# Will this change to a Trainium2 kernel pass its check?

The kernel runs 3 model parts in a row (olmo, olmoed, whisper) on the 8 cores of one Trainium2 chip. It is written with Tile and Bass and kept as a source tree under src/, which a build step joins into one file. The check builds it, runs it in the instruction-level simulator with the race detector on, and compares the outputs with a reference. The source before the change passes.

## The change

~~~diff
--- a/src/common/arena.py
+++ b/src/common/arena.py
@@ -35,18 +35,20 @@
     def __init__(self, arena, index, banks, stream, credits):
         self.arena, self.tc, self.nc, self.consts = arena, arena.tc, arena.nc, arena.consts
         self.index, self.banks, self.axis = index, dict(zip("UV", banks)), AXIS_X
-        self.stream, self.credits, self.line = stream, credits, arena.line
+        self.stream, self.credits = stream, credits
     def sb(self, name, shape, dtype=BF16):
         return self.arena.sb(f"{name}.{self.index}", shape, dtype)
     def bank(self, which, shape, dtype=F32):
         return self.arena.bank(self.banks[which], shape, dtype)
-    def close(self, i=0):
-        part = self.line.exchange.parts[i]
-        self.line.exchange.close(i)
-        for name, tile in part.items():
-            if name in self.credits:
-                probe = self.arena.sb("probe", [1, 1], F32)
-                self.stream.allow(self.credits[name], self.nc.gpsimd.tensor_copy(probe[:], first(tile)))
+    @property
+    def phase(self):
+        return self.arena.line.phase
+    def close(self, name):
+        tile = self.phase[name]
+        self.phase.close(name)
+        if name in self.credits:
+            probe = self.arena.sb("probe", [1, 1], F32)
+            self.stream.allow(self.credits[name], self.nc.gpsimd.tensor_copy(probe[:], first(tile)))
 def first(tile):
     ap = tile[:1]
     while len(ap.shape) > 2:
--- a/src/common/exchange.py
+++ b/src/common/exchange.py
@@ -2,31 +2,28 @@
 ROWS = "R p f -> S p R f"
 ON_ROWS = "R p f -> S (R p) f"
 SPREAD = "R t S c -> S t R c"
-class Exchange:
+class Phase:
     def __init__(self, tc, parts):
-        self.parts, self.incs, self.left = parts, [0] * len(parts), len(parts)
-        outs = [t[:] for part in parts for t in part.values()]
+        self.parts, self.incs, self.left = parts, dict.fromkeys(parts, 0), set(parts)
+        outs = [t[:] for tiles in parts.values() for t in tiles]
         self.context = tc.collective(replica_groups=GROUPS, shared_outs=outs, sems=len(parts))
         self.handle = self.context.__enter__()
+        self.sems = dict(zip(parts, self.handle.sems))
     def __getitem__(self, name):
-        return next(part[name] for part in self.parts if name in part)
-    def _send(self, name, out, mine, **pattern):
-        i = next(i for i, part in enumerate(self.parts) if name in part)
-        self.incs[i] += self.handle.remote_dma_broadcast_einops(out, mine, remote_sem=self.handle.sems[i], **pattern)
-    def gather(self, name, mine, pattern):
-        self._send(name, self[name][:], mine, repeat=pattern)
+        return self.parts[name][0]
+    def gather(self, name, mine, pattern, i=0):
+        self.incs[name] += self.handle.remote_dma_broadcast_einops(self.parts[name][i][:], mine, remote_sem=self.sems[name], repeat=pattern)
     def spread(self, name, mine, pattern, rows):
-        self._send(name, self[name][:rows], mine, rearrange=pattern)
-    def close(self, i=0):
-        self.handle.wait_inc(self.handle.sems[i], self.incs[i], acquire=[t[:] for t in self.parts[i].values()])
-        self.left -= 1
+        self.incs[name] += self.handle.remote_dma_broadcast_einops(self[name][:rows], mine, remote_sem=self.sems[name], rearrange=pattern)
+    def close(self, name):
+        self.handle.wait_inc(self.sems[name], self.incs[name], acquire=[t[:] for t in self.parts[name]])
+        self.left.remove(name)
         if not self.left:
             self.context.__exit__(None, None, None)
 class Line:
     def __init__(self, tc):
-        self.tc, self.exchange = tc, None
-    def expect(self, *parts):
-        assert self.exchange is None or not self.exchange.left, "the last exchange is still open"
-        self.exchange = Exchange(self.tc, parts)
-        return self.exchange
+        self.tc, self.phase = tc, None
+    def open(self, parts):
+        assert self.phase is None or not self.phase.left, f"still open: {self.phase.left}"
+        self.phase = Phase(self.tc, parts)
 
--- a/src/common/heads.py
+++ b/src/common/heads.py
@@ -15,6 +15,8 @@
     for k in range(16):
         nc.tensor.matmul(bank[:], hT[:, k, :], w[k], start=k == 0, stop=k == 15)
     w.done()
+def parts(lane, pages):
+    return [[lane.sb("ss_all", [CORES * 2 * len(pages), P], F32)]] + [[lane.arena.sb(p, [P, CORES, 2 * P])] for p in pages]
 class Heads:
     def __init__(self, lane, cfg, tables, kT, values):
         self.lane, self.cfg, self.tables, self.kT, self.values = lane, cfg, tables, kT, values
@@ -45,16 +47,15 @@
         nc.tensor.matmul(rows[:], self.ss[:], c.ident32[:], start=True, stop=True)
         mine = lane.sb("ss_rows", [2 * n, P], F32)
         nc.scalar.copy(mine[:], rows[:])
-        x = lane.line.exchange
-        x.gather("ss", mine[:], ON_ROWS)
-        lane.close()
+        x, ss = lane.phase, self.names[0]
+        x.gather(ss, mine[:], ON_ROWS)
+        lane.close(ss)
         qT = self.turn("qT", [self.rot[g][:, h, :] for g in range(n) for h in range(2)])
         self.qT = lane.sb("qT", [P, 2 * n, P])
         nc.vector.tensor_copy(self.qT[:], qT[:])
         yield 500, self.cfg.gap
         total = self.bank("row", [P, 2 * n])
-        nc.tensor.matmul(total[:], x["ss"][:], c.pick[2 * n][:], start=True, stop=True)
-        lane.line.expect(*({f"mix{g}": lane.arena.sb(p, [P, CORES, 2 * P])} for g, p in enumerate(self.mix_pages)))
+        nc.tensor.matmul(total[:], x[ss][:], c.pick[2 * n][:], start=True, stop=True)
         f, self.scales = lane.sb("factors", [P, 2 * n], F32), lane.sb("scales", [P, 2, n], F32)
         inverse_root(lane, f[:], total[:], 2048, self.cfg.eps)
         if self.r is not None:
@@ -108,10 +109,10 @@
         nc.scalar.activation(recip[:], sums[:], ACT.Ln)
         nc.scalar.activation(recip[:], recip[:], ACT.Exp, scale=-1.0)
         nc.vector.tensor_tensor(mixT[:], mix[:], recip[:], op=ALU.mult)
-        x = lane.line.exchange
-        x.gather(f"mix{g}", mixT[:].rearrange("p h t -> p (h t)"), ROWS)
-        lane.close(g)
-        return x[f"mix{g}"][:].rearrange("p r (h t) -> p (r h) t", h=2)
+        x, name = lane.phase, self.names[1 + g]
+        x.gather(name, mixT[:].rearrange("p h t -> p (h t)"), ROWS)
+        lane.close(name)
+        return x[name][:].rearrange("p r (h t) -> p (r h) t", h=2)
     def out_project(self, g, heads, wo):
         y = self.bank(f"y{g}", [P, 2, P])
         for m in range(2):
@@ -119,9 +120,8 @@
                 self.nc.tensor.matmul(y[:, m, :], wo[k][:, m * P : (m + 1) * P], heads[:, k, :], start=k == 0, stop=k == 15)
         wo.done()
         return y
-    def run(self, x, w, mix_pages, r=None, before=None):
-        self.mix_pages, n = mix_pages, 2 * self.n
-        self.lane.line.expect({"ss": self.lane.sb("ss_all", [CORES * n, P], F32)})
+    def run(self, x, w, names, r=None, before=None):
+        self.names = names
         yield from self.project(x, w, r, before)
         yield from self.norm_factors()
         yield from self.weigh()
--- a/src/common/layout.py
+++ b/src/common/layout.py
@@ -2,7 +2,7 @@
 SLOT_BYTES = 8192
 SLOTS = 16
 FIXED = [("ident", 256), ("mask", 256), ("ones", 256), ("ones32", 512), ("ident32", 512), ("scalars", 32), ("probe", 32), ("pick_2", 32), ("pick_4", 32)]
-FIXED += [("vec_1", 128), ("vec_2", 352), ("mem_kT", 4608), ("mem_v", 3840)]
+FIXED += [("vec_1", 128), ("vec_2", 352), ("mem_kT", 4608), ("mem_v", 3840), ("sums_x", 768)]
 FIXED += [(f"{k}_{i}", 1024) for i in range(3) for k in ("cos_table", "sin_table")]
 FIXED += [("kT_1", 1024), ("kT_2", 512)] + [(f"values_{i}", 512) for i in range(3)] + [("own", 1024), ("own_out", 512), ("gates", 32)]
 ROT = [("rot_0", 1024), ("rot_1", 1024), ("qT", 1024)]
@@ -28,23 +28,23 @@
 ]
 SMALL = [
     [("ss_all", 512), ("rows_0", 512), ("rows_1", 512), ("ss", 32), ("factors", 32), ("scales", 32), ("top", 32), ("r", 32), ("factor", 32)],
-    [("rows_0", 512), ("all_sums", 768), ("top", 32), ("merge_top", 96), ("merge_sum", 96), ("merge_w", 160), ("merge_s", 160), ("merge_r", 96)],
+    [("rows_0", 512), ("top", 32), ("merge_top", 96), ("merge_sum", 96), ("merge_w", 160), ("merge_s", 160), ("merge_r", 96)],
 ]
 GLU = [("clamped", 1024), ("sig", 1024), ("pre", 1024), ("hid", 512), ("hidT_0", 512), ("hidT_1", 512)]
 PAGES = [
-    ["x_nat_0", "mix_all_0", "rs_out_0", "mix_all_2", "rs_out_2", "nat_2", "rs_out_3"],
-    ["x_nat_1", "mix_all_1", "rs_out_1", "nat_0"],
-    ["y_all_0", "rs_in_0", "h_all_2"],
-    ["y_all_1", "rs_in_1", "nat_1"],
-    ["y2_all_0", "rs_in_2"],
-    ["y2_all_1", "out_all"],
+    ["x_nat_0", "mix_all_0", "rs_in_0", "rs_out_2", "nat_2", "rs_out_3"],
+    ["x_nat_1", "mix_all_1", "y2_all_0", "rs_in_2"],
+    ["y_all_0", "mix_all_2", "nat_0"],
+    ["y_all_1", "h_all_2"],
+    ["rs_in_1", "nat_1"],
+    ["y2_all_1"],
     [["xT_1"]],
     [],
-    ["hT_2", "x4T"],
+    ["rs_out_0", "hT_2", "rs_out_1", "x4T"],
 ]
 OVER_PAGES = {
-    1: [("mix_all_3", 4608), ("x_all_3", 3072), ("ln_t", 1920), ("ln_h", 1920), ("partials", 5440)],
-    6: [("bias_v", 640), ("q_self", 960), ("q_cross", 960), ("own_3", 768), ("rs_in_3", 4096)],
+    1: [("mix_all_3", 4608), ("x_all_c", 3072), ("x_all_m", 3072), ("partials", 5440), ("sums_c", 768), ("sums_m", 768)],
+    6: [("bias_v", 640), ("q_self", 960), ("q_cross", 960), ("own_3", 768), ("ln_t", 1920), ("ln_h", 1920)],
     8: [("cos_raw", 384), ("sin_raw", 384), ("gain_rows", 2048), ("vec_rows_1", 256), ("vec_rows_2", 256), ("bias_cv", 640)],
 }
 def build_plan():
--- a/src/common/norms.py
+++ b/src/common/norms.py
@@ -14,19 +14,20 @@
     row = lane.sb(f"row_{tile}", [1, P], F32)
     nc.scalar.copy(row[:], total[:])
     return row
-def own_part(lane, page, tile=0):
-    return {f"own{tile}": lane.arena.sb(page, [P, CORES, 2 * P]), f"rows{tile}": lane.sb(f"rows_{tile}", [CORES, P], F32)}
-def send_own(lane, own, squares, tile=0):
-    x = lane.line.exchange
-    x.gather(f"own{tile}", own[:].rearrange("p m t -> p (m t)"), ROWS)
-    x.gather(f"rows{tile}", square_row(lane, squares, tile)[:], ON_ROWS)
-    lane.close(tile)
-    return x[f"own{tile}"][:].rearrange("p r (m t) -> p (r m) t", m=2), x[f"rows{tile}"]
-def send_scaled(lane, y, gain, tile=0):
+def own_part(lane, page, row):
+    return [lane.arena.sb(page, [P, CORES, 2 * P]), lane.sb(f"rows_{row}", [CORES, P], F32)]
+def send_own(lane, name, own, squares, tile=0):
+    x = lane.phase
+    x.gather(name, own[:].rearrange("p m t -> p (m t)"), ROWS)
+    x.gather(name, square_row(lane, squares, tile)[:], ON_ROWS, 1)
+    lane.close(name)
+    every, rows = x.parts[name]
+    return every[:].rearrange("p r (m t) -> p (r m) t", m=2), rows
+def send_scaled(lane, name, y, gain, tile=0):
     yg = lane.sb(f"yg_{tile}", [P, 2, P])
     for m in range(2):
         lane.nc.vector.tensor_scalar(yg[:, m, :], y[:, m, :], gain[:, m : m + 1], None, op0=ALU.mult)
-    return send_own(lane, yg, y[:], tile)
+    return send_own(lane, name, yg, y[:], tile)
 def add_normed(lane, every, rows, eps, x):
     nc = lane.nc
     total = lane.bank("V", [P, P])
--- a/src/common/reduce.py
+++ b/src/common/reduce.py
@@ -1,14 +1,15 @@
 from src.common.consts import CORES, P
 from src.common.exchange import SPREAD
-def send_partials(lane, accs, mine, page, tokens=P):
-    nc = lane.nc
-    x = lane.line.expect({"partials": lane.arena.sb(page, [P, CORES, 256])})
+def partials_part(arena, page):
+    return [arena.sb(page, [P, CORES, 256])]
+def send_partials(lane, name, accs, mine, tokens=P):
+    nc, x = lane.nc, lane.phase
     flat = mine[:].rearrange("t s c -> t (s c)")
     for n, acc in enumerate(accs):
         (nc.vector.tensor_copy if n % 2 else nc.scalar.copy)(flat[:tokens, n * 512 : n * 512 + acc.shape[1]], acc[:tokens])
-    x.spread("partials", mine[:tokens], SPREAD, tokens)
-    lane.close()
-    return x["partials"]
+    x.spread(name, mine[:tokens], SPREAD, tokens)
+    lane.close(name)
+    return x[name]
 def sum_received(lane, every, tokens=P):
     y = lane.bank("U", [P, 2, tokens])
     for m in range(2):
--- a/src/olmo/config.py
+++ b/src/olmo/config.py
@@ -10,6 +10,6 @@
 GAP_FEED = 600
 GAP_SEND, GAP_SETTLE = 8500, 8500
 CREDIT = 16
-CREDITS = {"own0": 9}
-SETTLE_CREDITS = {"partials": 2, "own0": 4}
+CREDITS = {"y_0": 9}
+SETTLE_CREDITS = {"sum_0": 2, "y2_0": 4}
 
--- a/src/olmo/stages.py
+++ b/src/olmo/stages.py
@@ -1,9 +1,9 @@
 from src.common.consts import CORES, P
 from src.common.glu import glu
-from src.common.heads import Heads
+from src.common.heads import Heads, parts
 from src.common.norms import add_normed, own_part, send_scaled
 from src.common.order import chain
-from src.common.reduce import send_partials, sum_received
+from src.common.reduce import partials_part, send_partials, sum_received
 from src.common.transpose import to_channels, to_natural
 from src.olmo import config
 def load_x(arena, w, g):
@@ -16,16 +16,19 @@
         self.x = arena.sb("xT_1", [P, 16, 2 * P])
     def tile(self, g):
         return self.x[:, :, g * P : (g + 1) * P]
+    def parts(self):
+        lane = self.lane
+        heads = parts(lane, ("mix_all_0", "mix_all_1"))
+        return dict(zip(("ss", "mix_0", "mix_1"), heads)) | {f"y_{g}": own_part(lane, f"y_all_{g}", g) for g in range(2)}
     def attend(self, nats, w, tables, values, aside):
         arena, lane, gain = self.arena, self.lane, "olmo_g_a2"
         turn = lambda g: to_channels(arena, config.TURN_BANKS, nats[g], self.tile(g))
         yield from turn(0)
         heads = Heads(lane, config.HEADS, tables, arena.sb("kT_1", [P, 2, 2 * P]), values)
-        mixes = yield from heads.run(self.x, w, ("mix_all_0", "mix_all_1"), before=lambda g: g and chain(turn(1), aside))
-        lane.line.expect(own_part(lane, "y_all_0", 0), own_part(lane, "y_all_1", 1))
+        mixes = yield from heads.run(self.x, w, ("ss", "mix_0", "mix_1"), before=lambda g: g and chain(turn(1), aside))
         sent = []
         for g in range(2):
-            sent.append(send_scaled(lane, heads.out_project(g, mixes[g], w["o"]), self.vec[gain], g))
+            sent.append(send_scaled(lane, f"y_{g}", heads.out_project(g, mixes[g], w["o"]), self.vec[gain], g))
             yield 3500, config.GAP_OUT * g
         self.second = sent[1]
         add_normed(lane, *sent[0], config.EPS, self.tile(0))
@@ -39,13 +42,14 @@
     def feed(self, blocks, gap):
         self.accs = []
         yield from glu(self.arena, self.x, [lambda b=b: b for b in blocks], self.accs, gap=gap)
+    def parts(self, lane):
+        g = self.g
+        return {f"sum_{g}": partials_part(self.arena, f"rs_in_{g}"), f"y2_{g}": own_part(lane, f"y2_all_{g}", 0)}
     def send(self, lane):
-        self.received = send_partials(lane, self.accs, self.arena.sb(f"rs_out_{self.g}", [P, CORES, 256]), f"rs_in_{self.g}")
+        self.received = send_partials(lane, f"sum_{self.g}", self.accs, self.arena.sb(f"rs_out_{self.g}", [P, CORES, 256]))
         yield 0, config.GAP_SEND
     def settle(self, lane):
-        y = sum_received(lane, self.received)
-        lane.line.expect(own_part(lane, f"y2_all_{self.g}"))
-        sent = send_scaled(lane, y, self.vec["olmo_g_m2"])
+        sent = send_scaled(lane, f"y2_{self.g}", sum_received(lane, self.received), self.vec["olmo_g_m2"])
         yield 1800, config.GAP_SETTLE
         add_normed(lane, *sent, config.EPS, self.x)
         yield 300, 1000
--- a/src/olmoed/config.py
+++ b/src/olmoed/config.py
@@ -5,7 +5,7 @@
 LANE_BANKS = (6, 7)
 EXPERTS = 4
 GAP_SEND = 4000
-CREDITS = {"ss": 3, "mix0": 2, "own0": 26, "partials": 0}
+CREDITS = {"ss_2": 3, "mix_2": 2, "h": 26, "sum_2": 0}
 GAP = 300
 WAIT = 2700
 
--- a/src/olmoed/stages.py
+++ b/src/olmoed/stages.py
@@ -1,9 +1,9 @@
 import concourse.bass as bass
 from src.common.consts import ACT, ALU, CORES, F32, P
 from src.common.glu import glu
-from src.common.heads import Heads
+from src.common.heads import Heads, parts
 from src.common.norms import inverse_root, own_part, send_own
-from src.common.reduce import send_partials, sum_received
+from src.common.reduce import partials_part, send_partials, sum_received
 from src.olmoed import config, plan
 def scaled_input(arena, x, gain):
     h = arena.sb("hT_2", [P, 16, P])
@@ -33,19 +33,23 @@
         self.arena, self.lane, self.vec = arena, lane, vec
         self.weights = plan.attention_weights(stream, w)
         self.blocks = plan.expert_blocks(stream, w, config.EXPERTS)
+    def parts(self):
+        lane = self.lane
+        return dict(zip(("ss_2", "mix_2"), parts(lane, ("mix_all_2",)))) | {"h": own_part(lane, "h_all_2", 1)}
+    def late_parts(self):
+        return {"sum_2": partials_part(self.arena, "rs_in_2")}
     def attend(self, x, table, values, pid):
         arena, lane, nc, vec = self.arena, self.lane, self.lane.nc, self.vec
         h, kT = scaled_input(arena, x, vec["olmoed_g_a"]), arena.sb("kT_2", [P, 2, P])
         heads = Heads(lane, config.HEADS, [lambda: table], kT, values)
-        (mix,) = yield from heads.run(h, self.weights, ("mix_all_2",), input_factor(lane, x))
-        lane.line.expect(own_part(lane, "h_all_2"))
+        (mix,) = yield from heads.run(h, self.weights, ("ss_2", "mix_2"), input_factor(lane, x))
         y = heads.out_project(0, mix, self.weights["o"])
         self.own = own = arena.sb("own", [P, 2, P], F32)
         nc.vector.tensor_tensor(own[:], x[:, bass.ds(pid * 2, 2), :], y[:], op=ALU.add)
         h = lane.sb("yg_0", [P, 2, P])
         for m in range(2):
             nc.vector.tensor_scalar(h[:, m, :], own[:, m, :], vec["olmoed_g_m"][:, m : m + 1], None, op0=ALU.mult)
-        self.h, self.rows = send_own(lane, h, own[:])
+        self.h, self.rows = send_own(lane, "h", h, own[:])
         yield 3500, config.GAP_SEND
     def experts(self, gates):
         arena, lane = self.arena, self.lane
@@ -56,7 +60,7 @@
         yield from glu(arena, self.h, self.blocks, self.accs, r, lambda u: factor[:, u // 2 : u // 2 + 1], gap=config.GAP)
     def send(self):
         lane = self.lane
-        self.received = send_partials(lane, self.accs, self.arena.sb("rs_out_2", [P, CORES, 256]), "rs_in_2")
+        self.received = send_partials(lane, "sum_2", self.accs, self.arena.sb("rs_out_2", [P, CORES, 256]))
         yield 0, 3500
     def settle(self):
         y = sum_received(self.lane, self.received)
--- a/src/schedule.py
+++ b/src/schedule.py
@@ -52,17 +52,27 @@
             made.append(table(2))
             yield 300, 0
         first = olmo.Layer(arena, lane(0, olmo_config.LANE_BANKS, olmo_config.CREDITS), vec)
+        line = arena.line
+        line.open(first.parts())
         side = weave(first.attend(x_nat, weights, [lambda: table(0), lambda: table(1)], values[:2], aside()), memory.fill())
         a, b = (olmo.TokenTile(first, g) for g in range(2))
+        def open_next():
+            line.open(a.parts(lanes[0]) | block.parts() | b.parts(lanes[1]))
+            yield 300, 0
         lanes = [lane(i, olmo_config.SETTLE_BANKS, c) for i, c in enumerate((olmo_config.SETTLE_CREDITS, {}))]
-        finish(weave(a.feed(blocks, olmo_config.GAP_FEED), chain(first.attend_second(), side or ())))
+        lanes = [lane(i, olmo_config.SETTLE_BANKS, c) for i, c in enumerate((olmo_config.SETTLE_CREDITS, {}))]
+        feed = a.feed(blocks, olmo_config.GAP_FEED)
+        finish(weave(feed, chain(first.attend_second(), open_next(), side or ())))
         side = weave(chain(a.send(lanes[0]), a.settle(lanes[0])), b.feed(blocks, 0))
         finish(weave(block.attend(a.x, made[0], values[2:], pid), side))
         pause = lambda: iter([(olmoed_config.WAIT, 0)])
         stores = [olmo.store(arena, t, g, outs[0], (6, 7)) for g, t in enumerate((a, b))]
         last = whisper.Block(arena, lane(1, whisper_config.BANKS, whisper_config.CREDITS), stream, w3, vec3)
         last.load()
-        side = chain(b.send(lanes[1]), pause(), b.settle(lanes[1]), *stores)
+        def open_last():
+            line.open(block.late_parts() | last.first_parts())
+            yield 300, 0
+        side = chain(b.send(lanes[1]), pause(), b.settle(lanes[1]), open_last(), *stores)
         finish(weave(block.experts(gates), side))
         whisper_plan.add_vectors(vec3, w3, whisper_plan.own_columns(nc.sync))
         vec3.load(nc.sync)
@@ -73,6 +83,7 @@
         nat = arena.sb("nat_2", [P, 2048])
         warm = warmth(arena, 5, made[0][0][:].rearrange("p h a e -> p (h a e)"))
         weave(last.enter(mine), warm)
+        line.open(last.parts())
         side = chain(to_natural(arena, (4,), last.input, nat), warm)
         weave(last.attend(), side)
         nc.scalar.dma_start(out=outs[1], in_=nat[:])
--- a/src/whisper/block.py
+++ b/src/whisper/block.py
@@ -1,11 +1,11 @@
 from src.common.consts import F32, P
 from src.whisper import config as c
 from src.whisper import plan
-from src.whisper.cross import cross_attention, expect_partials, merge
-from src.whisper.ffn import feed, finish, split_own
-from src.whisper.norm import expect_own, layer_norm, send_own
+from src.whisper.cross import cross_attention, merge, merge_part
+from src.whisper.ffn import feed, finish, parts, split_own
+from src.whisper.norm import layer_norm, own_part, send_own
 from src.whisper.project import accumulate, add_own
-from src.whisper.selfattn import expect_heads, project_heads, self_attention
+from src.whisper.selfattn import heads_part, project_heads, self_attention
 class Block:
     def __init__(self, arena, lane, stream, w, vec):
         self.arena, self.lane, self.nc, self.stream, self.w = arena, lane, arena.nc, stream, w
@@ -15,6 +15,7 @@
         at = plan.own_columns(self.nc.sync)
         self.wt = {k: s.k_tiles(w[f"w_{k}"]) for k in ("q", "k", "v")}
         self.wt["o"] = plan.self_out(s, w["w_o"], at)
+        self.slot = s.scratch([P, 16, 256])
         self.wt["cq"] = s.k_tiles(w["w_cq"])
         self.wt["co"] = plan.cross_out(s, w["w_co"], at)
         self.wt |= {k: s.k_tiles(w[f"w_{k}"]) for k in ("up", "down")}
@@ -25,46 +26,46 @@
         nc.sync.dma_start(out=self.bias_v[:], in_=self.w["b_v"].partition_broadcast(P))
         for q in (self.q_self, self.q_cross):
             nc.gpsimd.memset(q[:], 0.0)
-    def send(self, x):
-        x, self.sums = send_own(self.lane, x)
+    def first_parts(self):
+        return {"x": own_part(self.lane, "x4T", P, "sums_x")}
+    def parts(self):
+        arena, out = self.arena, {"heads": heads_part(self.arena), "merge": merge_part(self.arena)}
+        return out | {k: own_part(self.lane, f"x_all_{k}", c.T, f"sums_{k}") for k in ("c", "m")} | parts(self.slot[0])
+    def send(self, name, x):
+        x, self.sums = send_own(self.lane, name, x)
         self.x = x[:, : c.KT, : c.T]
         return x
-    def send_own(self):
+    def send_own(self, name):
         x = self.lane.sb("x", [P, 2, c.T])
         self.nc.vector.tensor_copy(x[:], self.own[:])
-        self.send(x)
+        self.send(name, x)
     def enter(self, mine):
-        expect_own(self.lane, "x4T", P)
-        self.input = self.send(mine)
+        self.input = self.send("x", mine)
         self.own = self.arena.sb("own_3", [P, 2, c.T], F32)
         self.nc.vector.tensor_copy(self.own[:], mine[:, :, : c.T])
         yield 300, 3000
     def attend(self):
         lane, nc, v = self.lane, self.nc, self.vec
-        expect_heads(lane)
         h = layer_norm(lane, self.x, self.sums, v("g_a"), v("b_a"))
         yield 300, 2400
         heads = yield from self_attention(lane, h, self.wt, {"q": v("b_q"), "k": v("b_k")}, self.bias_v, self.q_self, (0, 1, 2, 3, 7))
         y = yield from project_heads(lane, heads, self.wt["o"])
-        expect_own(lane, "x_all_3", c.T)
         for k in ("q", "k", "v"):
             self.wt[k].done()
         add_own(nc, self.own, y, v("b_o"))
-        self.send_own()
+        self.send_own("c")
         yield 1500, 3000
     def cross(self, memory):
         lane, v = self.lane, self.vec
-        expect_partials(lane)
         h = layer_norm(lane, self.x, self.sums, v("g_c"), v("b_c"))
         yield 300, 2400
         partial = yield from cross_attention(lane, h, self.wt["cq"], v("b_cq"), self.q_cross, memory)
         mixed = yield from merge(lane, partial)
-        expect_own(lane, "x_all_3", c.T)
         y = lane.bank("U", [P, 2, c.T])
         accumulate(self.nc, y, [(self.wt["co"][k], mixed[:, k, :]) for k in range(c.KT)])
         self.wt["co"].done()
         add_own(self.nc, self.own, y, v("b_co"))
-        self.send_own()
+        self.send_own("m")
         yield 2000, 3000
     def feed(self, out):
         lane, v = self.lane, self.vec
--- a/src/whisper/config.py
+++ b/src/whisper/config.py
@@ -11,5 +11,5 @@
 BANKS = (6, 7)
 MEMORY_BANKS = (6, 7)
 PARTS = ((0, 128), (128, 128), (256, 64))
-CREDITS = {"sums": 4, "heads": 1, "partials": 1}
+CREDITS = {"x": 5, "heads": 1, "c": 4, "merge": 1}
 
--- a/src/whisper/cross.py
+++ b/src/whisper/cross.py
@@ -43,14 +43,14 @@
     nc.vector.tensor_copy(partial[:, :WORDS].bitcast(BF16).rearrange("t (h e) -> t h e", h=c.HEADS), out[:])
     yield 5000, 0
     return partial
-def expect_partials(lane):
-    lane.line.expect({"partials": lane.arena.sb("partials", [c.T, CORES, WORDS + 2 * c.HEADS], F32)})
+def merge_part(arena):
+    return [arena.sb("partials", [c.T, CORES, WORDS + 2 * c.HEADS], F32)]
 def merge(lane, partial):
     nc, T, arena, H = lane.nc, c.T, lane.arena, c.HEADS
-    x = lane.line.exchange
-    every = x["partials"]
-    x.gather("partials", partial[:], ROWS)
-    lane.close()
+    x = lane.phase
+    every = x["merge"]
+    x.gather("merge", partial[:], ROWS)
+    lane.close("merge")
     yield 0, 3000
     pairs = every[:].rearrange("t (g b) w -> t g b w", b=2)
     sums, low = pairs[:, :, :, WORDS : WORDS + H], pairs[:, :, :, WORDS + H :]
--- a/src/whisper/ffn.py
+++ b/src/whisper/ffn.py
@@ -3,6 +3,8 @@
 from src.common.reduce import send_partials
 from src.whisper import config as c
 HID = 5
+def parts(slot):
+    return {"sum_3": [slot[:, :CORES, :]], "out": [slot[: c.T, CORES:, :]]}
 def hidden(lane, h, w, bias):
     nc, out = lane.nc, lane.arena.bank(4, [P, HID, c.T])
     for f in range(HID):
@@ -23,7 +25,7 @@
         for n, a in enumerate(accs):
             nc.tensor.matmul(a[:], hid[:, f, :], w["down"][f][:, n * 512 : n * 512 + a.shape[1]], start=f == 0, stop=f == HID - 1)
     w["down"].done()
-    every = send_partials(lane, accs, mine, "rs_in_3", c.T)
+    every = send_partials(lane, "sum_3", accs, mine, c.T)
     yield 5000, 3500
     return every
 def split_own(lane, own, bias):
@@ -36,7 +38,7 @@
     return high, low
 def finish(lane, every, terms, out):
     nc, T, ident = lane.nc, c.T, lane.consts.ident
-    x = lane.line.expect({"out": lane.arena.sb("out_all", [T, CORES, 256])})
+    x = lane.phase
     y = lane.bank("U", [T, 256])
     for r in range(CORES):
         nc.tensor.matmul(y[:], ident[:T, :T], every[:T, r, :], start=r == 0, stop=False)
@@ -46,6 +48,6 @@
     nat = lane.sb("nat", [T, 256])
     nc.vector.tensor_copy(nat[:], y[:])
     x.gather("out", nat[:], ROWS)
-    lane.close()
+    lane.close("out")
     nc.sync.dma_start(out=out, in_=x["out"][:, : c.OWNERS, :].rearrange("t r c -> t (r c)"))
 
--- a/src/whisper/norm.py
+++ b/src/whisper/norm.py
@@ -1,11 +1,11 @@
 from src.common.consts import ACT, ALU, CORES, F32, P
 from src.common.exchange import ON_ROWS, ROWS
 from src.whisper import config as c
-def expect_own(lane, page, tokens):
-    lane.line.expect({"x": lane.arena.sb(page, [P, CORES, 2 * tokens]), "sums": lane.sb("all_sums", [CORES, 2 * c.T], F32)})
-def send_own(lane, x):
-    nc, T, exchange = lane.nc, c.T, lane.line.exchange
-    exchange.gather("x", x[:].rearrange("p m t -> p (m t)"), ROWS)
+def own_part(lane, page, tokens, sums):
+    return [lane.arena.sb(page, [P, CORES, 2 * tokens]), lane.arena.sb(sums, [CORES, 2 * c.T], F32)]
+def send_own(lane, name, x):
+    nc, T, phase = lane.nc, c.T, lane.phase
+    phase.gather(name, x[:].rearrange("p m t -> p (m t)"), ROWS)
     sq = lane.sb("squares", [P, 2, T], F32)
     nc.scalar.activation(sq[:], x[:, :, :T], ACT.Square)
     total = lane.bank("V", [1, 2, T])
@@ -14,9 +14,10 @@
             nc.tensor.matmul(total[:, i, :], ones[:, :1], src[:, m, :T], start=m == 0, stop=m == 1)
     sums = lane.sb("sums", [1, 2 * T], F32)
     nc.scalar.copy(sums[:], total[:].rearrange("o i t -> o (i t)"))
-    exchange.gather("sums", sums[:], ON_ROWS)
-    lane.close()
-    return exchange["x"][:].rearrange("p r (m t) -> p (r m) t", m=2), exchange["sums"]
+    phase.gather(name, sums[:], ON_ROWS, 1)
+    lane.close(name)
+    every, sums = phase.parts[name]
+    return every[:].rearrange("p r (m t) -> p (r m) t", m=2), sums
 def layer_norm(lane, x, sums, gain, bias):
     nc, T, half = lane.nc, c.T, c.KT // 2
     share = lane.sb("share", [c.OWNERS, P], F32)
--- a/src/whisper/selfattn.py
+++ b/src/whisper/selfattn.py
@@ -41,16 +41,16 @@
     for rows, which, n in ((slice(0, 64), slice(0, 5, 2), 3), (slice(64, 128), slice(1, 4, 2), 2)):
         nc.vector.tensor_tensor(heads[rows, :n, :], mix[rows, which, :], inverse[rows, which, :], op=ALU.mult)
     return heads
-def expect_heads(lane):
-    lane.line.expect({"heads": lane.arena.sb("mix_all_3", [P, CORES, 3 * c.T])})
+def heads_part(arena):
+    return [arena.sb("mix_all_3", [P, CORES, 3 * c.T])]
 def lane0(arena, name, shape, dtype=None):
     return arena.sb(f"{name}.0", shape, dtype) if dtype else arena.sb(f"{name}.0", shape)
 def project_heads(lane, heads, wo):
     T = c.T
-    x = lane.line.exchange
+    x = lane.phase
     every = x["heads"]
     x.gather("heads", heads[:].rearrange("p i t -> p (i t)"), ROWS)
-    lane.close()
+    lane.close("heads")
     yield 500, 3000
     steps = [(wo[0][:n, i, g], every[:n, 2 * g, i * T : (i + 1) * T]) for g in range(c.GROUPS) for i, (_, n) in enumerate(c.PARTS)]
     y = lane.bank("U", [P, 2, T])
~~~

## Review

The diff merges many short exchanges into a few long-lived phases and reshuffles the page plan in layout.py. First question: how does src/schedule.py order the stages around the points where line.open is added?

~~~text
$ cat -n src/schedule.py | sed -n '1,80p'
1	from src.common.arena import Arena, Lane
2	from src.common.consts import ENGINES, P
3	from src.common.order import chain, finish, warmth, weave
4	from src.common.rope import tables
5	from src.common.stream import Stream
6	from src.common.transpose import to_natural
7	from src.common.vectors import Vectors, load_all
8	from src.olmo import config as olmo_config
9	from src.olmo import plan as olmo_plan
10	from src.olmo import stages as olmo
11	from src.olmoed import config as olmoed_config
12	from src.olmoed import stages as olmoed
13	from src.whisper import block as whisper
14	from src.whisper import config as whisper_config
15	from src.whisper import memory as whisper_memory
16	from src.whisper import plan as whisper_plan
17	ORDERED = {ENGINES.PE, ENGINES.Activation, ENGINES.DVE, ENGINES.Pool, ENGINES.SP}
18	def load_rope(arena, w1, w2):
19	    raw = [arena.sb(n, [P, 3, 64]) for n in ("cos_raw", "sin_raw")]
20	    gains = arena.sb("gain_rows", [1, 2, 512])
21	    loads = []
22	    for i, (w, part) in enumerate(((w1, slice(0, 2)), (w2, slice(2, 3)))):
23	        loads += [(t[:, part, :], w[k].rearrange("(g p) e -> p g e", p=P)) for k, t in zip(("cos", "sin"), raw)]
24	        loads += [(gains[:, i, 256 * j : 256 * (j + 1)], w[k].unsqueeze(0)) for j, k in enumerate(("g_qn", "g_kn"))]
25	    load_all(arena.tc, arena.nc.scalar, loads, [*raw, gains], "rope")
26	    return lambda i: tables(arena, i, 5, gains[:, i // 2, :], *(t[:, i, :] for t in raw))
27	def run(tc, ins, outs):
28	    nc = tc.nc
29	    layers = {n: {k.removeprefix(n + "_"): v for k, v in ins.items() if k.startswith(n + "_")} for n in ("olmo", "olmoed", "whisper")}
30	    w1, w2, w3 = layers.values()
31	    with tc.manual_schedule(engines=ORDERED):
32	        arena = Arena(tc)
33	        stream, vec, vec3 = Stream(arena), Vectors(arena, 1), Vectors(arena, 2)
34	        pid = nc.vector.partition_id()
35	        x_nat = [olmo.load_x(arena, w1, 0)]
36	        table = load_rope(arena, w1, w2)
37	        lane = lambda i, banks, credits: Lane(arena, i, banks, stream, credits)
38	        weights = olmo_plan.attention_weights(stream, w1)
39	        memory = whisper_memory.Memory(arena, stream, w3, vec)
40	        blocks = olmo_plan.glu_blocks(stream, w1)
41	        block = olmoed.Block(arena, lane(0, olmoed_config.LANE_BANKS, olmoed_config.CREDITS), stream, w2, vec)
42	        stream.allow(3)
43	        x_nat.append(olmo.load_x(arena, w1, 1))
44	        for name, src in (("olmo_g_a2", w1["g_a2"]), ("olmo_g_m2", w1["g_m2"]), ("olmoed_g_a", w2["g_a"]), ("olmoed_g_m", w2["g_m"]), ("whisper_b_ck", w3["b_ck"])):
45	            vec.add(name, src)
46	        gates = arena.sb("gates", [P, olmoed_config.EXPERTS])
47	        vec.load(nc.sync, [(gates, w2["gates"]), (memory.bias, w3["b_cv"].partition_broadcast(P))])
48	        stream.allow(olmo_config.CREDIT - 3)
49	        values, made = [arena.sb(f"values_{i}", [P, 256]) for i in range(3)], []
50	        def aside():
51	            vec.flip(5)
52	            made.append(table(2))
53	            yield 300, 0
54	        first = olmo.Layer(arena, lane(0, olmo_config.LANE_BANKS, olmo_config.CREDITS), vec)
55	        side = weave(first.attend(x_nat, weights, [lambda: table(0), lambda: table(1)], values[:2], aside()), memory.fill())
56	        a, b = (olmo.TokenTile(first, g) for g in range(2))
57	        lanes = [lane(i, olmo_config.SETTLE_BANKS, c) for i, c in enumerate((olmo_config.SETTLE_CREDITS, {}))]
58	        finish(weave(a.feed(blocks, olmo_config.GAP_FEED), chain(first.attend_second(), side or ())))
59	        side = weave(chain(a.send(lanes[0]), a.settle(lanes[0])), b.feed(blocks, 0))
60	        finish(weave(block.attend(a.x, made[0], values[2:], pid), side))
61	        pause = lambda: iter([(olmoed_config.WAIT, 0)])
62	        stores = [olmo.store(arena, t, g, outs[0], (6, 7)) for g, t in enumerate((a, b))]
63	        last = whisper.Block(arena, lane(1, whisper_config.BANKS, whisper_config.CREDITS), stream, w3, vec3)
64	        last.load()
65	        side = chain(b.send(lanes[1]), pause(), b.settle(lanes[1]), *stores)
66	        finish(weave(block.experts(gates), side))
67	        whisper_plan.add_vectors(vec3, w3, whisper_plan.own_columns(nc.sync))
68	        vec3.load(nc.sync)
69	        last.prepare()
70	        finish(block.send())
71	        vec3.flip(0)
72	        mine = block.settle()
73	        nat = arena.sb("nat_2", [P, 2048])
74	        warm = warmth(arena, 5, made[0][0][:].rearrange("p h a e -> p (h a e)"))
75	        weave(last.enter(mine), warm)
76	        side = chain(to_natural(arena, (4,), last.input, nat), warm)
77	        weave(last.attend(), side)
78	        nc.scalar.dma_start(out=outs[1], in_=nat[:])
79	        weave(chain(last.cross(memory), last.feed(outs[2])), warm)
80	        arena.close()
~~~

The diff changes PAGES, OVER_PAGES, SMALL and FIXED in src/common/layout.py. Question: how does build_plan turn these lists into byte offsets, and which tiles share a page?

~~~text
$ cat -n src/common/layout.py | sed -n '1,80p'
1	PAGE = 4096
2	SLOT_BYTES = 8192
3	SLOTS = 16
4	FIXED = [("ident", 256), ("mask", 256), ("ones", 256), ("ones32", 512), ("ident32", 512), ("scalars", 32), ("probe", 32), ("pick_2", 32), ("pick_4", 32)]
5	FIXED += [("vec_1", 128), ("vec_2", 352), ("mem_kT", 4608), ("mem_v", 3840)]
6	FIXED += [(f"{k}_{i}", 1024) for i in range(3) for k in ("cos_table", "sin_table")]
7	FIXED += [("kT_1", 1024), ("kT_2", 512)] + [(f"values_{i}", 512) for i in range(3)] + [("own", 1024), ("own_out", 512), ("gates", 32)]
8	ROT = [("rot_0", 1024), ("rot_1", 1024), ("qT", 1024)]
9	HEADS = [("pT_0", 512), ("pT_1", 1024), ("mixT_0", 512), ("mixT_1", 512)]
10	TILE = lambda g: [(f"{n}_{g}", 512) for n in ("yg", "sq", "row")]
11	NORM = [("log", 512), ("rbc", 256), ("part0", 1024), ("part1", 1024)]
12	LANES = [
13	    [
14	        ROT + [("rope_a", 1024), ("rope_b", 1024)],
15	        ROT + [("ss_rows", 512)],
16	        ROT + HEADS + [("probs_0", 512), ("probs_1", 1024)],
17	        ROT + HEADS + [("recip_0", 1024), ("recip_1", 1024)],
18	        TILE(0) + TILE(1) + NORM,
19	        [("sq_a", 1024), ("sq_b", 1024)],
20	        [("kT", 576), ("v", 640), ("shifted", 1920), ("weights", 960), ("weightsT", 960), ("inverse", 1920)],
21	        [("cross_0", 1536), ("cross_1", 1536), ("cross_2", 1536), ("crossT_0", 1152), ("crossT_1", 1152), ("partial", 704)],
22	    ],
23	    [
24	        TILE(0) + NORM,
25	        [("heads", 576), ("x", 384), ("squares", 768), ("sums", 768), ("share", 512), ("mean", 384), ("var", 384), ("inv", 384), ("hid_T", 960), ("high", 384), ("low", 384), ("nat", 512)],
26	        [("even", 2560), ("odd", 2560), ("mixed", 1920)],
27	    ],
28	]
29	SMALL = [
30	    [("ss_all", 512), ("rows_0", 512), ("rows_1", 512), ("ss", 32), ("factors", 32), ("scales", 32), ("top", 32), ("r", 32), ("factor", 32)],
31	    [("rows_0", 512), ("all_sums", 768), ("top", 32), ("merge_top", 96), ("merge_sum", 96), ("merge_w", 160), ("merge_s", 160), ("merge_r", 96)],
32	]
33	GLU = [("clamped", 1024), ("sig", 1024), ("pre", 1024), ("hid", 512), ("hidT_0", 512), ("hidT_1", 512)]
34	PAGES = [
35	    ["x_nat_0", "mix_all_0", "rs_out_0", "mix_all_2", "rs_out_2", "nat_2", "rs_out_3"],
36	    ["x_nat_1", "mix_all_1", "rs_out_1", "nat_0"],
37	    ["y_all_0", "rs_in_0", "h_all_2"],
38	    ["y_all_1", "rs_in_1", "nat_1"],
39	    ["y2_all_0", "rs_in_2"],
40	    ["y2_all_1", "out_all"],
41	    [["xT_1"]],
42	    [],
43	    ["hT_2", "x4T"],
44	]
45	OVER_PAGES = {
46	    1: [("mix_all_3", 4608), ("x_all_3", 3072), ("ln_t", 1920), ("ln_h", 1920), ("partials", 5440)],
47	    6: [("bias_v", 640), ("q_self", 960), ("q_cross", 960), ("own_3", 768), ("rs_in_3", 4096)],
48	    8: [("cos_raw", 384), ("sin_raw", 384), ("gain_rows", 2048), ("vec_rows_1", 256), ("vec_rows_2", 256), ("bias_cv", 640)],
49	}
50	def build_plan():
51	    plan = {}
52	    def put(entries, at, suffix=""):
53	        for name, size in entries:
54	            plan[name + suffix] = (at, size)
55	            at += -(-size // 32) * 32
56	        return at
57	    at = put(FIXED + GLU, 0)
58	    for lane, groups in enumerate(LANES):
59	        at = put(SMALL[lane], at, f".{lane}")
60	        at = max(put(group, at, f".{lane}") for group in groups)
61	    for i, names in enumerate(PAGES):
62	        end = put(OVER_PAGES.get(i, ()), at)
63	        assert end <= at + PAGE * (len(PAGES) - i)
64	        for name in names:
65	            put([(name, PAGE)] if isinstance(name, str) else [(name[0], 2 * PAGE)], at)
66	        at += PAGE
67	    return plan, at
~~~

Names map to fixed offsets and page 0 holds x_nat_0 and mix_all_0, while run() would open the first phase before attend reads x_nat. A new tile at an offset that an older tile still needs is the first hazard named. Question: which doc lines describe explicit offsets, tile release and overlap?

~~~text
$ grep -rnE 'offset=|overlap|shared_outs|release' docs
(library or docs, not printed)
~~~

The stages of the first layer decide when x_nat is read. Question: in src/olmo/stages.py, where are x_nat tiles allocated and where does the first read lie relative to run()?

~~~text
$ cat -n src/olmo/stages.py | sed -n '1,70p'
1	from src.common.consts import CORES, P
2	from src.common.glu import glu
3	from src.common.heads import Heads
4	from src.common.norms import add_normed, own_part, send_scaled
5	from src.common.order import chain
6	from src.common.reduce import send_partials, sum_received
7	from src.common.transpose import to_channels, to_natural
8	from src.olmo import config
9	def load_x(arena, w, g):
10	    nat = arena.sb(f"x_nat_{g}", [P, 2048])
11	    arena.nc.sync.dma_start(out=nat[:], in_=w["x"][g * P : (g + 1) * P, :])
12	    return nat
13	class Layer:
14	    def __init__(self, arena, lane, vec):
15	        self.arena, self.lane, self.vec = arena, lane, vec
16	        self.x = arena.sb("xT_1", [P, 16, 2 * P])
17	    def tile(self, g):
18	        return self.x[:, :, g * P : (g + 1) * P]
19	    def attend(self, nats, w, tables, values, aside):
20	        arena, lane, gain = self.arena, self.lane, "olmo_g_a2"
21	        turn = lambda g: to_channels(arena, config.TURN_BANKS, nats[g], self.tile(g))
22	        yield from turn(0)
23	        heads = Heads(lane, config.HEADS, tables, arena.sb("kT_1", [P, 2, 2 * P]), values)
24	        mixes = yield from heads.run(self.x, w, ("mix_all_0", "mix_all_1"), before=lambda g: g and chain(turn(1), aside))
25	        lane.line.expect(own_part(lane, "y_all_0", 0), own_part(lane, "y_all_1", 1))
26	        sent = []
27	        for g in range(2):
28	            sent.append(send_scaled(lane, heads.out_project(g, mixes[g], w["o"]), self.vec[gain], g))
29	            yield 3500, config.GAP_OUT * g
30	        self.second = sent[1]
31	        add_normed(lane, *sent[0], config.EPS, self.tile(0))
32	        yield 300, 0
33	    def attend_second(self):
34	        add_normed(self.lane, *self.second, config.EPS, self.tile(1))
35	        yield 300, 0
36	class TokenTile:
37	    def __init__(self, layer, g):
38	        self.arena, self.g, self.vec, self.x = layer.arena, g, layer.vec, layer.tile(g)
39	    def feed(self, blocks, gap):
40	        self.accs = []
41	        yield from glu(self.arena, self.x, [lambda b=b: b for b in blocks], self.accs, gap=gap)
42	    def send(self, lane):
43	        self.received = send_partials(lane, self.accs, self.arena.sb(f"rs_out_{self.g}", [P, CORES, 256]), f"rs_in_{self.g}")
44	        yield 0, config.GAP_SEND
45	    def settle(self, lane):
46	        y = sum_received(lane, self.received)
47	        lane.line.expect(own_part(lane, f"y2_all_{self.g}"))
48	        sent = send_scaled(lane, y, self.vec["olmo_g_m2"])
49	        yield 1800, config.GAP_SETTLE
50	        add_normed(lane, *sent, config.EPS, self.x)
51	        yield 300, 1000
52	def store(arena, tile, g, out, banks):
53	    nat = arena.sb(f"nat_{g}", [P, 2048])
54	    yield from to_natural(arena, banks, tile.x, nat)
55	    arena.nc.scalar.dma_start(out=out[g * P : (g + 1) * P, :], in_=nat[:])
56	    yield 0, 0
~~~

src/olmo/stages.py line 22 reads nats[0] inside attend, after the point where the change opens phase one. The offset grep pointed to docs/trainium-docs/programming-models/02-tile.md line 48. Question: what happens there when an overlapped tile is still read after the new one is first written?

~~~text
$ cat -n docs/trainium-docs/programming-models/02-tile.md | sed -n '26,100p'
(library or docs, not printed)
~~~

The Tile page says a tile's first write waits for the last use of tiles written earlier on its bytes, and that shared_outs name peers' writes. Phase one opens before turn(1) in the changed run(), so the code between is decisive. Question: in src/common/heads.py, which work precedes the before(g) step of project, and which engines does it use?

~~~text
$ cat -n src/common/heads.py | sed -n '1,70p'
1	from dataclasses import dataclass
2	from src.common.consts import ACT, ALU, CORES, F32, P
3	from src.common.exchange import ON_ROWS, ROWS
4	from src.common.norms import inverse_root
5	from src.common.rope import rotate
6	from src.common.transpose import flip
7	@dataclass
8	class HeadsConfig:
9	    eps: float
10	    scale: float
11	    gap: int
12	    gap_mix: int
13	    banks: dict
14	def project(nc, hT, w, bank):
15	    for k in range(16):
16	        nc.tensor.matmul(bank[:], hT[:, k, :], w[k], start=k == 0, stop=k == 15)
17	    w.done()
18	class Heads:
19	    def __init__(self, lane, cfg, tables, kT, values):
20	        self.lane, self.cfg, self.tables, self.kT, self.values = lane, cfg, tables, kT, values
21	        self.nc, self.n = lane.nc, len(tables)
22	    def bank(self, name, shape, dtype=F32):
23	        return self.lane.arena.bank(self.cfg.banks[name], shape, dtype)
24	    def project(self, x, w, r, before):
25	        nc, lane = self.nc, self.lane
26	        self.ss, self.rot = lane.sb("ss", [P, 2 * self.n], F32), []
27	        for g in range(self.n):
28	            yield from before and before(g) or ()
29	            hT = x[:, :, g * P : (g + 1) * P]
30	            qk = self.bank(f"qk{g}", [P, 512])
31	            project(nc, hT, w["qk"], qk)
32	            self.r = r and (yield from r)
33	            scale = 1.0 if r is None else self.r
34	            v = self.bank(f"v{g}", [P, 256])
35	            project(nc, hT, w["v"], v)
36	            junk = lane.sb("rope_b", [P, 256])
37	            for i in range(2):
38	                nc.scalar.activation(junk[:], qk[:, 256 * i : 256 * (i + 1)], ACT.Square, scale=scale, accum_out=self.ss[:, 2 * g + i : 2 * g + i + 1])
39	            nc.scalar.activation(self.values[g][:], v[:], ACT.Copy, scale=scale)
40	            self.rot.append(rotate(lane, qk[:], *self.tables[g](), g))
41	            yield 6300, 0
42	    def norm_factors(self):
43	        nc, lane, n, c = self.nc, self.lane, self.n, self.lane.consts
44	        rows = self.bank("row", [2 * n, P])
45	        nc.tensor.matmul(rows[:], self.ss[:], c.ident32[:], start=True, stop=True)
46	        mine = lane.sb("ss_rows", [2 * n, P], F32)
47	        nc.scalar.copy(mine[:], rows[:])
48	        x = lane.line.exchange
49	        x.gather("ss", mine[:], ON_ROWS)
50	        lane.close()
51	        qT = self.turn("qT", [self.rot[g][:, h, :] for g in range(n) for h in range(2)])
52	        self.qT = lane.sb("qT", [P, 2 * n, P])
53	        nc.vector.tensor_copy(self.qT[:], qT[:])
54	        yield 500, self.cfg.gap
55	        total = self.bank("row", [P, 2 * n])
56	        nc.tensor.matmul(total[:], x["ss"][:], c.pick[2 * n][:], start=True, stop=True)
57	        lane.line.expect(*({f"mix{g}": lane.arena.sb(p, [P, CORES, 2 * P])} for g, p in enumerate(self.mix_pages)))
58	        f, self.scales = lane.sb("factors", [P, 2 * n], F32), lane.sb("scales", [P, 2, n], F32)
59	        inverse_root(lane, f[:], total[:], 2048, self.cfg.eps)
60	        if self.r is not None:
61	            nc.vector.tensor_scalar(f[:], f[:], self.r, None, op0=ALU.mult)
62	        for g in range(n):
63	            k = self.rot[g][:, 2:, :]
64	            nc.vector.tensor_scalar(k, k, f[:, 2 * g + 1 : 2 * g + 2], None, op0=ALU.mult)
65	        for i, s in enumerate((self.cfg.scale, -self.cfg.scale)):
66	            nc.gpsimd.tensor_scalar(self.scales[:, i, :], f[:, 0::2], s, None, op0=ALU.mult)
67	    def turn(self, name, blocks):
68	        bank = self.lane.arena.bank(self.cfg.banks[name], [P, len(blocks), P], blocks[0].dtype)
69	        for j, b in enumerate(blocks):
70	            self.nc.tensor.transpose(bank[:, j, :], b, self.lane.consts.ident[:])
~~~

Pool carries the credit probes at least. Question: which lines in the whole of src/ use the gpsimd engine?

~~~text
$ grep -rnE 'gpsimd|handle|collective|Pool' src
src/whisper/selfattn.py:38:    nc.gpsimd.memset(heads[64:, 2, :], 0.0)
src/whisper/norm.py:23:    nc.gpsimd.memset(share[:], 1.0 / c.D)
src/whisper/block.py:27:            nc.gpsimd.memset(q[:], 0.0)
src/whisper/ffn.py:19:    nc.gpsimd.memset(mine[: c.T, c.OWNERS :, :], 0.0)
src/schedule.py:17:ORDERED = {ENGINES.PE, ENGINES.Activation, ENGINES.DVE, ENGINES.Pool, ENGINES.SP}
src/common/arena.py:49:                self.stream.allow(self.credits[name], self.nc.gpsimd.tensor_copy(probe[:], first(tile)))
src/common/consts.py:21:            nc.gpsimd.memset(tile[:], value)
src/common/consts.py:23:            nc.gpsimd.affine_select(out=tile[:], in_=tile[:], pattern=[[-1, P]], compare_op=compare, fill=fill, base=0, channel_multiplier=1)
src/common/consts.py:25:            nc.gpsimd.memset(self.scalars[:, i : i + 1], value)
src/common/consts.py:27:        nc.gpsimd.tensor_copy(self.ident32[:], self.ident[:])
src/common/vectors.py:16:        self.arena.nc.gpsimd.memset(self.rows[:], 0.0)
src/common/exchange.py:9:        self.context = tc.collective(replica_groups=GROUPS, shared_outs=outs, sems=len(parts))
src/common/exchange.py:10:        self.handle = self.context.__enter__()
src/common/exchange.py:15:        self.incs[i] += self.handle.remote_dma_broadcast_einops(out, mine, remote_sem=self.handle.sems[i], **pattern)
src/common/exchange.py:21:        self.handle.wait_inc(self.handle.sems[i], self.incs[i], acquire=[t[:] for t in self.parts[i].values()])
src/common/heads.py:66:            nc.gpsimd.tensor_scalar(self.scales[:, i, :], f[:, 0::2], s, None, op0=ALU.mult)
~~~

Between the opening of phase one and turn(1) none of the listed Pool instructions is one that PE needs, so the entry of phase one can likely wait for the x_nat reads. Next, schedule.py lines 68 and 71 load and flip vec3 after the diff's open_last has opened x4T, and layout.py places vec_rows_2 inside page 8 with x4T. Question: in src/common/vectors.py, when is the vec_rows tile allocated, written and read?

~~~text
$ cat -n src/common/vectors.py | sed -n '1,60p'
1	from src.common.consts import BF16, F32, P
2	class Vectors:
3	    def __init__(self, arena, group):
4	        self.arena, self.group, self.at, self.next, self.pieces = arena, group, {}, 0, []
5	    def add(self, name, src):
6	        n, first = src.shape[0], self.next
7	        full = n // P
8	        if full:
9	            self.pieces.append((slice(first, first + full), P, src[: full * P].rearrange("(k p) -> k p", p=P)))
10	        if n % P:
11	            self.pieces.append((slice(first + full, first + full + 1), n % P, src[full * P :].rearrange("(k p) -> k p", k=1)))
12	        self.next += -(-n // P)
13	        self.at[name] = (first, self.next)
14	    def load(self, queue, also=()):
15	        self.rows = self.arena.sb(f"vec_rows_{self.group}", [P, P], BF16)
16	        self.arena.nc.gpsimd.memset(self.rows[:], 0.0)
17	        loads = [(self.rows[rows, :n], src) for rows, n, src in self.pieces] + [(t[:], src) for t, src in also]
18	        load_all(self.arena.tc, queue, loads, [self.rows, *(t for t, _ in also)], f"vectors_{self.group}")
19	    def flip(self, bank):
20	        nc, arena = self.arena.nc, self.arena
21	        t = arena.bank(bank, [P, P], BF16)
22	        nc.tensor.transpose(t[:], self.rows[:], arena.consts.ident[:])
23	        self.columns = arena.sb(f"vec_{self.group}", [P, self.next], F32)
24	        nc.vector.tensor_copy(self.columns[:], t[:, : self.next])
25	    def __getitem__(self, name):
26	        a, b = self.at[name]
27	        return self.columns[:, a:b]
28	def load_all(tc, queue, loads, tiles, name):
29	    sem = tc.alloc_semaphore(name)
30	    with tc.tile_critical(name=name, done={(sem, 16 * len(loads)): [t[:] for t in tiles]}):
31	        for dst, src in loads:
32	            queue.dma_start(out=dst, in_=src).then_inc(sem, 16)
~~~

vectors.py line 16 memsets vec_rows_2 on Pool inside load, which run() reaches at line 68, after the side with open_last has been finished at line 66. vec_rows_2 starts 384+384+2048+256 = 3072 bytes into page 8, inside the 4096 bytes of x4T. Question: where does Tile handle shared_outs and the ready signal?

~~~text
$ grep -rnE 'shared_outs|ready signal|ready_signal|def _collective|written_by_ready' lib/concourse/tile.py
(library or docs, not printed)
~~~

Line 2429 of lib/concourse/tile.py gathers the shared access patterns for the ready signal inside _collective_alloc. Question: does that signal read or write those tiles in the tracking of Tile?

~~~text
$ cat -n lib/concourse/tile.py | sed -n '2412,2491p'
(library or docs, not printed)
~~~

Lines 2482 to 2487 of lib/concourse/tile.py issue the first signal on gpsimd, with the shared access patterns in release= unless the groups are HBM sibling pairs. Both sides of the page 8 conflict are fixed. Question: which lines of tile.py describe acquire or release as reading or writing a tile?

~~~text
$ grep -rnE 'acquire.*(read|writ)|release.*(read|writ)|(read|writ).*(acquire|release)' lib/concourse/tile.py
(library or docs, not printed)
~~~

Line 1232 of lib/concourse/tile.py speaks of releasing buffers that peers will write, and line 755 of the earlier accesses of acquire. Question: do lines 730 to 765 make wait_inc a later user of the acquired tile that must follow local accesses?

~~~text
$ cat -n lib/concourse/tile.py | sed -n '728,806p'
(library or docs, not printed)
~~~

Lines 728 to 806 of lib/concourse/tile.py trace wait_inc through gpsimd with the collective's token when its slot is not a kept semaphore; a buffer named in acquire= is used on this core, by what is traced afterwards, once the arrivals are in. They did not show how the tracker classes release. The open question for the run: does the build find the cycle between the early x4T phase and the Pool memset of vec_rows_2?

## Verdict

1. The change opens long phases early. Phase three (open_last: sum_2 and x) opens inside the side that schedule.py finishes at line 66; before, x4T was opened in enter (block.py line 37), after vec3.flip(0) at schedule.py line 71.
2. vec3.load (schedule.py line 68) allocates vec_rows_2 and memsets it on Pool (vectors.py lines 15-16). It lies 384+384+2048+256 = 3072 bytes into page 8, inside the 4096 bytes of x4T.
3. The ready signal (tile.py lines 2482-2487) releases x4T on Pool before that memset. An overlapping tile's first write waits for the last use of tiles written earlier (02-tile.md line 48). The gather into x4T comes after the memset in the fixed Pool order, and the arrival marker and the reads of x4T are traced later still. The memset waits for the last of these uses and they wait for it: a cycle. That release counts as a write is likely, not read; if it did not, peers could write over vec_rows_2, a data race.
4. Phase one over x_nat_0 and x_nat_1: the signal can wait for their reads, as none of the Pool lines found by grep that PE needs stands between the opening and turn(1); likely harmless.
5. hT_2 with rs_out_0 and rs_out_1 on page 8, the number of semaphores, and the credits with the scratch slot were not worked through: open, weighed less.
6. The risk that weighs most is step 3, and it comes out as a deadlock.

Forecast: deadlock.

## The check

~~~text
tile_stack_olmo_olmoed_whisper.py: 30 modules, 1356 lines
E   concourse.bass_interp.DeadlockException: Deadlock detected!
E   Tile vec_rows_2_411_2426 (needed by I-2427, InstMemset from src/common/vectors.py:16) is waiting for a slot of tag 'vec_rows_2_411' (without tag= or offset=, a tile's tag is its name) of pool 'sbuf' (bufs=1); live tiles on the bytes of that tag's free slots: x4T_385_2241.
E   If tiles on the same bytes must be live at the same time, give one of them other bytes, for example with offset= or a larger ring window.
Core 0 deadlocked waiting for tile slot vec_rows_2_411_2426 (space=SB, bytes=32768, tag=Some("vec_rows_2_411_sbuf_97")) in I-2427
(cores stuck: [0]; every core's waits and its program are in check.log)
1 failed
~~~

## Finding the cause

The build stopped at the memset of vec_rows_2, with x4T_385 live on its bytes, as the cycle of step 3. Question: at which lines of the changed src/ do open_last, vec3.load, enter and the layout entries stand?

~~~text
$ grep -rnE 'open_last|line\.open|vec3\.(load|flip)|last\.(enter|parts|first_parts)|vec_rows|"x4T"|"own_3"|"xT_1"|def enter' src
src/whisper/block.py:30:        return {"x": own_part(self.lane, "x4T", P, "sums_x")}
src/whisper/block.py:42:    def enter(self, mine):
src/whisper/block.py:44:        self.own = self.arena.sb("own_3", [P, 2, c.T], F32)
src/schedule.py:56:        line.open(first.parts())
src/schedule.py:60:            line.open(a.parts(lanes[0]) | block.parts() | b.parts(lanes[1]))
src/schedule.py:72:        def open_last():
src/schedule.py:73:            line.open(block.late_parts() | last.first_parts())
src/schedule.py:75:        side = chain(b.send(lanes[1]), pause(), b.settle(lanes[1]), open_last(), *stores)
src/schedule.py:78:        vec3.load(nc.sync)
src/schedule.py:81:        vec3.flip(0)
src/schedule.py:85:        weave(last.enter(mine), warm)
src/schedule.py:86:        line.open(last.parts())
src/common/vectors.py:15:        self.rows = self.arena.sb(f"vec_rows_{self.group}", [P, P], BF16)
src/common/layout.py:41:    [["xT_1"]],
src/common/layout.py:43:    ["rs_out_0", "hT_2", "rs_out_1", "x4T"],
src/common/layout.py:47:    6: [("bias_v", 640), ("q_self", 960), ("q_cross", 960), ("own_3", 768), ("ln_t", 1920), ("ln_h", 1920)],
src/common/layout.py:48:    8: [("cos_raw", 384), ("sin_raw", 384), ("gain_rows", 2048), ("vec_rows_1", 256), ("vec_rows_2", 256), ("bias_cv", 640)],
src/olmo/stages.py:16:        self.x = arena.sb("xT_1", [P, 16, 2 * P])
~~~

The stuck tile is known by name. Question: which other instructions and tiles does check.log list as waiting at the stop?

~~~text
$ grep -rnE 'waiting|blocked|x4T|needed by|slot of tag' check.log
2:Core 0, ins I-3573, InstRemoteWaitInc from src/common/vectors.py:30 deadlocked waiting for instruction I-2427, InstMemset from src/common/vectors.py:16 to complete in instruction I-3573
3:Core 0, ins I-3574, InstNoOp from src/common/vectors.py:30 deadlocked waiting for instruction I-3573, InstRemoteWaitInc from src/common/vectors.py:30 to start in instruction I-3574
4:Core 0, ins I-2429, BassTileCriticalSection from src/common/vectors.py:30 deadlocked waiting for instruction I-3573, InstRemoteWaitInc from src/common/vectors.py:30 to start in instruction I-2429
5:Core 0, ins I-2429, BassTileCriticalSection from src/common/vectors.py:30 deadlocked waiting for instruction I-3574, InstNoOp from src/common/vectors.py:30 to start in instruction I-2429
6:Core 0, ins I-2446, InstRemoteWaitInc from src/common/vectors.py:30 deadlocked waiting for instruction I-3573, InstRemoteWaitInc from src/common/vectors.py:30 to complete in instruction I-2446
7:Core 0, ins I-2446, InstRemoteWaitInc from src/common/vectors.py:30 deadlocked waiting for instruction I-2429, BassTileCriticalSection from src/common/vectors.py:30 to start in instruction I-2446
8:Core 0, ins I-3575, InstNoOp from src/common/vectors.py:30 deadlocked waiting for instruction I-2446, InstRemoteWaitInc from src/common/vectors.py:30 to start in instruction I-3575
9:Core 0, ins I-3575, InstNoOp from src/common/vectors.py:30 deadlocked waiting for instruction I-2429, BassTileCriticalSection from src/common/vectors.py:30 to start in instruction I-3575
10:Core 0, ins I-3576, InstRemoteWaitInc from src/common/vectors.py:30 deadlocked waiting for instruction I-2446, InstRemoteWaitInc from src/common/vectors.py:30 to complete in instruction I-3576
11:Core 0, ins I-3576, InstRemoteWaitInc from src/common/vectors.py:30 deadlocked waiting for instruction I-3574, InstNoOp from src/common/vectors.py:30 to start in instruction I-3576
12:Core 0, ins I-3576, InstRemoteWaitInc from src/common/vectors.py:30 deadlocked waiting for instruction I-3575, InstNoOp from src/common/vectors.py:30 to start in instruction I-3576
13:Core 0, ins I-2450, InstDMACopy from src/whisper/block.py:26 deadlocked waiting for instruction I-3576, InstRemoteWaitInc from src/common/vectors.py:30 to start in instruction I-2450
14:Core 0, ins I-2451, InstMemset from src/whisper/block.py:28 deadlocked waiting for instruction I-2427, InstMemset from src/common/vectors.py:16 to start in instruction I-2451
15:Core 0, ins I-2452, InstMemset from src/whisper/block.py:28 deadlocked waiting for instruction I-2451, InstMemset from src/whisper/block.py:28 to start in instruction I-2452
16:Core 0, ins I-2458, InstRemoteDMABroadcastHostgenTriggerAnt from src/common/exchange.py:17 deadlocked waiting for instruction I-2452, InstMemset from src/whisper/block.py:28 to start in instruction I-2458
[cut]
~~~

open_last opens x4T at schedule.py line 73, before vec3.load at line 78, and check.log holds the Pool memset I-2427 with the send I-2458 queued behind it. Question: does the build finish, and do the outputs match, once vec_rows_2 has bytes outside x4T?

The message names vec_rows_2, whose memset at vectors.py line 16 waits for x4T_385. The change opens x4T in open_last (schedule.py line 73), inside the side finished before vec3.load (line 78). In layout.py line 48 vec_rows_2 starts 384+384+2048+256 = 3072 bytes into page 8, inside the 4096 bytes of x4T (line 43). check.log shows on Pool: memset I-2451 waits for I-2427 to start, I-2452 for I-2451, and the send I-2458 (exchange.py line 17) for I-2452. x4T stays live past the memset, which must start first: a cycle. Before the change x4T was opened in enter, behind vec3.flip(0).

~~~diff
--- a/src/common/layout.py
+++ b/src/common/layout.py
@@ -44,8 +44,8 @@
 ]
 OVER_PAGES = {
     1: [("mix_all_3", 4608), ("x_all_c", 3072), ("x_all_m", 3072), ("partials", 5440), ("sums_c", 768), ("sums_m", 768)],
-    6: [("bias_v", 640), ("q_self", 960), ("q_cross", 960), ("own_3", 768), ("ln_t", 1920), ("ln_h", 1920)],
-    8: [("cos_raw", 384), ("sin_raw", 384), ("gain_rows", 2048), ("vec_rows_1", 256), ("vec_rows_2", 256), ("bias_cv", 640)],
+    6: [("bias_v", 640), ("q_self", 960), ("q_cross", 960), ("own_3", 768), ("ln_t", 1920), ("ln_h", 1920), ("vec_rows_2", 256)],
+    8: [("cos_raw", 384), ("sin_raw", 384), ("gain_rows", 2048), ("vec_rows_1", 256), ("bias_cv", 640)],
 }
 def build_plan():
     plan = {}
~~~

vec_rows_2 now follows ln_h on page 6, at 7168 of the 8192 bytes of xT_1, whose last readers stand ahead of vec3.load. The memset then waits for finished work, the build likely orders the kernel, and the check likely passes with the three early phases kept.

~~~text
tile_stack_olmo_olmoed_whisper.py: 30 modules, 1356 lines
Relative error of output 0 in the simulator: 5.906e-03
Relative error of output 1 in the simulator: 6.335e-03
Relative error of output 2 in the simulator: 7.388e-03
1 passed
~~~

## Why

The change opens x4T in open_last (src/schedule.py line 73), ahead of vec3.load at line 78, while src/common/layout.py kept vec_rows_2 3072 bytes into page 8, inside x4T's 4096 bytes. The build stopped in Tile's scheduler: the memset of vec_rows_2 (src/common/vectors.py line 16) waited for x4T. check.log shows a send, I-2458, queued behind that memset through I-2451 and I-2452; it is the spread (src/common/exchange.py line 17) of sum_2, and x4T's own gather comes later, in enter. With vec_rows_2 moved to page 6, the check passed, which bears the shared bytes out as the cause, given the early opening. Carry away: the order failed where vec_rows_2 was first written between the opening of x4T on its bytes and x4T's gather, and held where that write came before the opening or used other bytes.

Read before the verdict: src/schedule.py:1-80, src/common/layout.py:1-80, src/olmo/stages.py:1-70, docs/trainium-docs/programming-models/02-tile.md:26-100, src/common/heads.py:1-70, src/common/vectors.py:1-60, lib/concourse/tile.py:2412-2491, lib/concourse/tile.py:728-806.
